# Will this change to a Trainium2 kernel pass its check?

The kernel runs 3 model parts in a row (unet, rnnt, qwen05) on the 8 cores of one Trainium2 chip. It is written with Tile and Bass and kept as a source tree under src/, which a build step joins into one file. The check builds it, runs it in the instruction-level simulator with the race detector on, and compares the outputs with a reference. The source before the change passes.

## The change

~~~diff
--- a/src/common/arena.py
+++ b/src/common/arena.py
@@ -5,8 +5,8 @@
 KB = 1024
 SIZE = 207 * KB + 512
 REGIONS = {
-    "consts": (0, 1.75),
-    "tables": (1.75, 11.25),
+    "consts": (0, 2),
+    "tables": (2, 11.25),
     "unet out": (11.25, 12.5),
     "unet weights": (12.5, 27.5),
     "rnnt rows": (12.5, 15.25),
@@ -28,6 +28,7 @@
     "zeros": (162, 164),
     "unet more": (164, 165.5),
     "angles": (205, 207.5),
+    "qwen scales": (205, 206.25),
     "qwen slots": (162, 190),
 }
 class Arena:
--- a/src/common/consts.py
+++ b/src/common/consts.py
@@ -8,6 +8,7 @@
         self.ident = put("ident", [128, 128], BF16)
         self.groups = put("groups", [80, 80], F32)
         self.neg_half = put("neg_half", [128, 1], F32)
+        self.ones = put("ones", [2, 128], BF16)
         self.centers, self.scratch = put("centers", [80, 80], F32), put("scratch", [1, 8], F32)
         self.looks = {name: put(f"look_{name}", [1, 8], F32) for name in ("act", "dve", "pool")}
         g = k.nc.gpsimd
@@ -15,6 +16,7 @@
             g.memset(t[:], 0.0)
         g.memset(self.ident32[:], 1.0)
         g.memset(self.neg_half[:], -0.5)
+        g.memset(self.ones[:], 1.0)
         g.affine_select(out=self.ident32[:], in_=self.ident32[:], pattern=[[-1, 128]], compare_op=ALU.is_equal, fill=0.0, base=0, channel_multiplier=1)
         g.tensor_copy(self.ident[:], self.ident32[:])
         wide = self.groups[:].rearrange("p (g i) -> p g i", i=20)
--- a/src/qwen05/config.py
+++ b/src/qwen05/config.py
@@ -14,6 +14,7 @@
 WARM = (0, 6, 2, 0)
 ROW, MIX, PART, LANES = 0, 1, 2, 4
 OUT = 8
+SCALE = 9
 FIRST = 640
 X = 3
 MASKED = -(2.0**100)
--- a/src/qwen05/heads.py
+++ b/src/qwen05/heads.py
@@ -25,7 +25,7 @@
         k, p, h, norm = self.k, self.p, self.h, self.norm
         for line, n in h.ready if self.behind else ():
             s.pe.wait(line, n)
-        steps = {(0, False): 1, (1, True): 2} if norm else {}
+        steps = {(0, False): 1, (1, False): 2, (2, False): 3} if norm else {}
         if norm:
             norm.step(s, 0)
         def beside(s, step, late):
--- a/src/qwen05/norm.py
+++ b/src/qwen05/norm.py
@@ -9,62 +9,101 @@
         self.k, self.p, self.h, self.gain, self.bank = k, p, h, gain, bank
     def uses(self):
         k, h, psum = self.k, self.h, self.k.arena.over(self.bank)
-        return dict(pe=[h.h, k.c.ident, *psum], act=[h.bank, h.sq, h.norm, h.h], dve=[h.bank, h.norm, h.h, self.p.cols, *psum], pool=[h.norm, k.c.neg_half])
+        return dict(
+            pe=[h.h, h.split, k.c.ident, *psum], act=[h.bank, h.sq, h.norm, h.h], dve=[h.bank, h.norm, h.split, h.h, self.p.cols, *psum],
+            pool=[h.norm, k.c.neg_half])
     def step(self, s, step):
-        v, h, n = self.k.nc.vector, self.h, self.h.norm
+        nc, v, h, n = self.k.nc, self.k.nc.vector, self.h, self.h.norm
+        ps = self.k.arena.banks(self.bank)
         if step == 0:
+            s.dve.wait(s.pe, s.pe.n)
             s.act.wait(s.pe, s.pe.n)
-            s.dve.wait(s.act, s.act.up(self.k.nc.scalar.activation(
-                out=h.sq[h.span, :], in_=h.both, func=ACTF.Square, scale=cf.C**-0.5, accum_out=n[h.span, 0:1])))
+            self.rows = [(s.dve, s.dve.up(v.tensor_copy(h.h[:, 0 : cf.WIDE], h.x[0]))), (s.act, s.act.up(nc.scalar.copy(h.h[:, cf.WIDE :], h.x[1])))]
+            s.act.wait(s.dve, self.rows[0][1])
+            self.squares = s.act.up(nc.scalar.activation(out=h.sq[h.span, :], in_=h.both, func=ACTF.Square, scale=cf.C**-0.5, accum_out=n[h.span, 0:1]))
+        elif step == 1:
+            for line, count in self.rows:
+                s.pe.wait(line, count)
+            s.dve.wait(s.pe, s.pe.up(turn.blocks(self.k, ps, [h.h[:, t * 128 : t * 128 + 128] for t in range(cf.KT)], cf.ROWS)))
+            turned = turn.view(ps, 128, cf.KT * cf.ROWS).rearrange("p (k s) -> p k s", s=cf.ROWS)
+            gain = self.p.gains[:, self.gain, :].unsqueeze(2).broadcast_to([128, cf.KT, cf.ROWS])
+            s.finished(s.dve, s.dve.up(v.tensor_tensor(out=h.cols[:], in0=turned, in1=gain, op=ALU.mult)), h.cols)
+        elif step == 2:
+            s.dve.wait(s.act, self.squares)
             for b in range(2):
                 s.dve.up(v.tensor_copy(n[h.rows[b], 1:2], n[h.rows[1 - b], 0:1]))
             s.dve.own()
             s.pool.wait(s.dve, s.dve.up(v.tensor_scalar(
                 out=n[h.span, 2:3], in0=n[h.span, 0:1], scalar1=n[h.span, 1:2], scalar2=cf.EPS, op0=ALU.add, op1=ALU.add)))
             self.rooted = roots.inverse(self.k, s, n[h.span, 3:4], n[h.span, 2:3], h.span.start)
-        elif step == 1:
+        elif step == 3:
             s.dve.wait(s.pool, self.rooted)
-            s.act.wait(s.pool, self.rooted)
-            scale = [n[rows, 3:4] for rows in h.rows]
-            self.scaled = [(s.dve, s.dve.up(v.tensor_scalar_mul(h.h[:, 0 : cf.WIDE], h.x[0], scale[0])))]
-            self.scaled.append((s.act, s.act.up(self.k.nc.scalar.activation(out=h.h[:, cf.WIDE :], in_=h.x[1], func=ACTF.Copy, scale=scale[1]))))
-        elif step == 2:
-            for line, count in self.scaled:
-                s.pe.wait(line, count)
-            ps = self.k.arena.banks(self.bank)
-            s.dve.wait(s.pe, s.pe.up(turn.blocks(self.k, ps, [h.h[:, t * 128 : t * 128 + 128] for t in range(cf.KT)], cf.ROWS)))
-            ps = turn.view(ps, 128, cf.KT * cf.ROWS).rearrange("p (k s) -> p k s", s=cf.ROWS)
-            gain = self.p.gains[:, self.gain, :].unsqueeze(2).broadcast_to([128, cf.KT, cf.ROWS])
-            s.finished(s.dve, s.dve.up(v.tensor_tensor(out=h.cols[:], in0=ps, in1=gain, op=ALU.mult)), h.cols)
+            mine = h.rows[0]
+            split(self.k, s, h.split[mine, :], n[mine, 3:4], ps, self.k.c.ident[mine, mine])
+            s.finished(s.dve, s.dve.up(v.tensor_copy(h.scale_row[:], turn.view(ps, 2, cf.ROWS))), h.scale_row)
     def send(self):
         send(self.k, self.h)
-def send(k, h, hold=False):
-    k.x.gather([(h.lane + cf.ROW, h.ht[:].rearrange("p r k s -> p r (k s)"), h.cols[:].rearrange("p k s -> p (k s)"))], "R p f -> S p R f", hold)
-def first(k, p, rows, work):
-    nc, v, n, twice = k.nc, k.nc.vector, work.w, slice(0, cf.C - cf.FIRST)
-    psum = k.arena.over(2)
-    pe = [rows, work.scaled, k.c.ident, *psum, *k.arena.over(cf.X)]
-    with order.section(k, dict(pool=[n]), act=[rows, work.sq, n], pe=pe, dve=[rows, work.sq, work.scaled, n, p.cols, *psum], pool=[n, k.c.neg_half]) as s:
-        s.act.up(nc.scalar.activation(out=work.sq[:, twice.stop :], in_=rows[:, twice.stop :], func=ACTF.Square, scale=cf.C**-0.5, accum_out=n[:, 0:1]))
-        s.dve.up(v.scalar_tensor_tensor(out=work.sq[:, twice], in0=rows[:, twice], scalar=2.0 / cf.C, in1=rows[:, twice], op0=ALU.mult, op1=ALU.mult, accum_out=n[:, 1:2]))
-        s.dve.wait(s.act, s.act.n)
+def split(k, s, parts, root, bank, ident):
+    v = k.nc.vector
+    s.dve.wait(s.dve, s.dve.up(v.tensor_copy(parts[:, 0:1], root)))
+    s.pe.wait(s.dve, s.dve.up(v.tensor_tensor(out=parts[:, 1:2], in0=root, in1=parts[:, 0:1], op=ALU.subtract)))
+    s.dve.wait(s.pe, s.pe.up(k.nc.tensor.transpose(turn.view(bank, 2, root.shape[0]), parts, ident)))
+def columns(h):
+    return h.lane + cf.ROW, h.ht[:].rearrange("p r k s -> p r (k s)"), h.cols[:].rearrange("p k s -> p (k s)")
+def row(h):
+    return cf.SCALE + h.g, h.scales[:], h.scale_row[:]
+def send(k, h):
+    k.x.gather([columns(h), row(h)], "R p f -> S p R f")
+def spread(k, s, h, bank):
+    ps = k.arena.banks(bank)[:, 0 : cf.HALF]
+    mm = k.nc.tensor.matmul(ps, lhsT=k.c.ones[:], rhs=h.scales[:].rearrange("p r s -> p (r s)"), start=True, stop=True)
+    s.act.wait(s.pe, s.pe.up(mm))
+    return s.act.up(k.nc.scalar.copy(h.scale[:], ps))
+class First(order.Stage):
+    BANK = 2
+    def __init__(self, k, p, rows, work):
+        self.k, self.p, self.x, self.work = k, p, rows, work
+    def uses(self):
+        k, p, x, work, n = self.k, self.p, self.x, self.work, self.work.w
+        psum = k.arena.over(self.BANK)
+        return dict(
+            act=[x, work.sq, n], pe=[x, p.split, k.c.ident, *psum, *k.arena.over(cf.X)], dve=[x, work.sq, n, p.split, p.cols, *psum],
+            pool=[n, k.c.neg_half])
+    def emit(self, s, copies):
+        k, p, x, work, n = self.k, self.p, self.x, self.work, self.work.w
+        nc, v, ps, twice = k.nc, k.nc.vector, k.arena.banks(self.BANK), slice(0, cf.C - cf.FIRST)
+        tiles = [x[:, t * 128 : t * 128 + 128] for t in range(cf.FIRST // 128)]
+        s.pe.wait(s.dve, copies[0])
+        turn.blocks(k, ps, tiles[0:2], 64)
+        s.pe.wait(s.act, copies[1])
+        turned = s.pe.up(turn.blocks(k, ps, tiles[2:], 64, 128))
+        s.dve.wait(s.dve, copies[0])
+        s.dve.up(v.scalar_tensor_tensor(out=work.sq[:, twice], in0=x[:, twice], scalar=2.0 / cf.C, in1=x[:, twice], op0=ALU.mult, op1=ALU.mult, accum_out=n[:, 1:2]))
+        s.act.wait(s.dve, copies[0])
+        s.act.wait(s.act, copies[1])
+        squares = s.act.up(nc.scalar.activation(out=work.sq[:, twice.stop :], in_=x[:, twice.stop :], func=ACTF.Square, scale=cf.C**-0.5, accum_out=n[:, 0:1]))
+        s.dve.wait(s.pe, turned)
+        columns = turn.view(ps, 128, cf.FIRST // 2).rearrange("p (k s) -> p k s", s=64)
+        for h in p.halves:
+            for lo, hi in ((0, 5), (5, 7)):
+                gain = p.gains[:, 0, lo:hi].unsqueeze(2).broadcast_to([128, hi - lo, cf.ROWS])
+                done = s.dve.up(v.tensor_tensor(out=h.cols[:, lo:hi, :], in0=columns[:, 0 : hi - lo, 32 * h.g : 32 * h.g + 32], in1=gain, op=ALU.mult))
+            s.finished(s.dve, done, h.cols)
+        s.dve.wait(s.act, squares)
         s.dve.own()
         s.pool.wait(s.dve, s.dve.up(v.tensor_scalar(out=n[:, 2:3], in0=n[:, 0:1], scalar1=n[:, 1:2], scalar2=cf.EPS, op0=ALU.add, op1=ALU.add)))
         for h in p.halves:
             mine = k.c.ident[0:64, 32 * h.g : 32 * h.g + 32]
             for b, at, part in ((0, 0, slice(0, cf.WIDE)), (1, 0, slice(cf.WIDE, cf.FIRST)), (1, cf.FIRST - cf.WIDE, twice)):
                 out = h.x[b][:, at : at + part.stop - part.start]
-                s.pe.up(nc.tensor.matmul(out, lhsT=mine, rhs=rows[:, part], start=at == 0, stop=True, skip_group_check=True))
+                s.pe.up(nc.tensor.matmul(out, lhsT=mine, rhs=x[:, part], start=at == 0, stop=True, skip_group_check=True))
         s.dve.wait(s.pool, roots.inverse(k, s, n[:, 3:4], n[:, 2:3]))
-        s.pe.wait(s.dve, s.dve.up(v.tensor_scalar_mul(work.scaled[:], rows[:], n[:, 3:4])))
-        s.dve.wait(s.pe, s.pe.up(turn.blocks(k, k.arena.banks(2), [work.scaled[:, t * 128 : t * 128 + 128] for t in range(cf.FIRST // 128)], 64)))
-        ps = turn.view(k.arena.banks(2), 128, cf.FIRST // 2).rearrange("p (k s) -> p k s", s=64)
+        split(k, s, p.split[:], n[:, 3:4], ps, k.c.ident[0:64, 0:64])
         for h in p.halves:
-            for lo, hi in ((0, 5), (5, 7)):
-                gain = p.gains[:, 0, lo:hi].unsqueeze(2).broadcast_to([128, hi - lo, cf.ROWS])
-                done = s.dve.up(v.tensor_tensor(out=h.cols[:, lo:hi, :], in0=ps[:, 0 : hi - lo, 32 * h.g : 32 * h.g + 32], in1=gain, op=ALU.mult))
-            s.finished(s.dve, done, h.cols)
-    for h in p.halves:
-        send(k, h, hold=h.g == 1)
-    k.x.gather([(cf.OUT, p.out1[t][:], rows[16 * t : 16 * t + 16, :]) for t in range(4)], "R s c -> S (R s) c")
+            s.finished(s.dve, s.dve.up(v.tensor_copy(h.scale_row[:], turn.view(ps, 2, 64)[:, 32 * h.g : 32 * h.g + 32])), h.scale_row)
+    def send(self):
+        a, b = self.p.halves
+        self.k.x.gather([columns(a), row(a), row(b)], "R p f -> S p R f")
+        self.k.x.gather([columns(b)], "R p f -> S p R f", hold=True)
+        self.k.x.gather([(cf.OUT, self.p.out1[t][:], self.x[16 * t : 16 * t + 16, :]) for t in range(4)], "R s c -> S (R s) c")
 
--- a/src/qwen05/plan.py
+++ b/src/qwen05/plan.py
@@ -9,7 +9,7 @@
         self.gate, self.up = put(f"q{i}_wg", [128, 7, cf.HID], BF16), put(f"q{i}_wu", [128, 7, cf.HID], BF16)
         self.down = put(f"q{i}_wd", [128, 5, cf.C], BF16)
 class Half:
-    def __init__(self, k, put, first, shared, slots, g):
+    def __init__(self, k, put, first, shared, slots, scales, own, g):
         self.g, self.tiles, self.lane = g, (2 * g, 2 * g + 1), cf.LANES * g
         name = lambda n: f"q{'ab'[g]}_{n}"
         [self.bank], at = k.arena.over(cf.X), 2 * cf.ROWS * g
@@ -18,6 +18,8 @@
         self.h2 = put(name("h2"), [cf.ROWS, cf.C], BF16)
         self.h, self.cols = put(name("h"), [cf.ROWS, cf.C], BF16), put(name("cols"), [128, cf.KT, cf.ROWS], BF16)
         self.sq, self.norm = put(name("sq"), [128, cf.WIDE], BF16), put(name("norm"), [128, 4], F32)
+        self.split, self.scale_row = own(name("split"), [128, 2], BF16), own(name("scale_row"), [2, cf.ROWS], BF16)
+        self.scales, self.scale = scales(name("scales"), [2, 8, cf.ROWS], BF16), own(name("scale"), [128, cf.HALF], F32)
         self.ht = first(name("ht"), [128, 8, cf.KT, cf.ROWS], BF16)
         self.raw = [put(name(f"raw{i}"), [128, cf.HALF], BF16) for i in range(2)]
         self.t1 = [put(name(f"t1{i}"), [128, cf.HALF], BF16) for i in range(2)]
@@ -31,7 +33,7 @@
         self.part = [put(name(f"part{t}"), [128, cf.C], BF16) for t in range(2)]
         self.parts = [shared(name(f"parts{t}"), [128, cf.C], BF16) for t in range(2)]
         self.slots = [slots(name(f"slots{t}"), [128, cf.C], BF16) for t in range(2)]
-        self.shared = [self.ht, self.mixes, *self.parts, *self.slots]
+        self.shared = [self.ht, self.scales, self.mixes, *self.parts, *self.slots]
 class Plan:
     def __init__(self, k):
         put = k.arena.region("tables")
@@ -41,7 +43,7 @@
         self.bv = put("q_bv", [128, 2, 128], BF16)
         self.rows, self.cols = put("q_rows", [4 + 4 * cf.KT, 128], BF16), put("q_cols", [128, 4 + 4 * cf.KT], F32)
         self.gains = self.cols[:, 4:].rearrange("p (n t) -> p n t", t=cf.KT)
-        put = k.arena.region("angles")
+        own, put = put, k.arena.region("angles")
         self.angles = [put(f"q_angle{i}", [128, 4, 32], BF16) for i in range(2)]
         self.angles4 = [put(f"q_angle4{i}", [128, 4, 4, 32], BF16) for i in range(2)]
         places = [k.arena.region(f"qwen half {g}") for g in range(2)]
@@ -49,9 +51,10 @@
         self.p = [put(f"q_p{i}", [128, 512], BF16) for i in range(4)]
         self.pt = [put(f"q_pt{i}", [128, 512], BF16) for i in range(2)]
         self.sg = [put(f"q_sg{i}", [128, cf.HALF], F32) for i in range(2)]
-        others = [k.arena.region(f"qwen {name}") for name in ("first", "shared", "slots")]
+        others = [k.arena.region(f"qwen {name}") for name in ("first", "shared", "slots", "scales")]
         out = k.arena.region("rnnt out")
-        self.halves = [Half(k, place, *others, g) for g, place in enumerate(places)]
+        self.halves = [Half(k, place, *others, own, g) for g, place in enumerate(places)]
+        self.pre, self.split = [put(f"q_pre{i}", [128, cf.HALF], F32) for i in range(2)], own("q_split", [64, 2], BF16)
         self.out1 = [out(f"q_out1{t}", [128, cf.FIRST], BF16) for t in range(4)]
         self.shared = [*self.out1, *(t for h in self.halves for t in h.shared)]
 
--- a/src/qwen05/project.py
+++ b/src/qwen05/project.py
@@ -3,6 +3,8 @@
 from src.common import order
 from src.common.arena import BF16
 from src.qwen05 import config as cf
+from src.qwen05 import norm
+SCALE = 0
 ACTF = mybir.ActivationFunctionType
 def by_core(t):
     return t.rearrange("p (r i s) -> p r i s", r=8, i=2)
@@ -14,8 +16,9 @@
     def uses(self):
         k, p, h, w = self.k, self.p, self.h, self.w
         rope = [*h.raw, *h.t1, *h.t2, h.q, h.k, p.cos, p.sin]
-        pe = [w.q, w.k, w.v, h.ht, h.vt, p.perm, k.c.ident, *h.raw, *k.arena.over(2, 4, 6)]
-        return dict(pe=pe, act=[*h.raw, p.cols, h.vt, h.v, *k.arena.over(2, 6)], dve=[*k.arena.over(4), *rope])
+        pe = [w.q, w.k, w.v, h.ht, h.vt, h.scales, p.perm, k.c.ident, k.c.ones, *h.raw, *k.arena.over(SCALE, 2, 4, 6)]
+        act, dve = [*h.raw, *p.pre, p.cols, h.v, h.scale, *k.arena.over(SCALE, 2)], [*k.arena.over(2, 4, 6), *p.pre, h.scale, h.vt, *rope]
+        return dict(pe=pe, act=act, dve=dve)
     def emit(self, s):
         k, p, h, w = self.k, self.p, self.h, self.w
         nc, v, pairs, at = k.nc, k.nc.vector, k.arena.pairs, slice(h.g * cf.HALF, (h.g + 1) * cf.HALF)
@@ -35,18 +38,20 @@
         raw = []
         for j, wt in enumerate((w.q, w.k)):
             ps = qk[:, j, 0 : cf.HALF]
-            s.act.wait(s.pe, s.pe.up(product(ps, wt, gate=j == 0)))
+            done = s.pe.up(product(ps, wt, gate=j == 0))
+            if j == 0:
+                s.dve.wait(s.act, norm.spread(k, s, h, SCALE))
+            s.dve.wait(s.pe, done)
+            s.act.wait(s.dve, s.dve.up(v.tensor_mul(p.pre[j][:], ps, h.scale[:])))
             bias = p.cols[:, 2 * w.layer + j : 2 * w.layer + j + 1]
-            raw.append(s.act.up(nc.scalar.activation(out=h.raw[j][:], in_=ps, func=ACTF.Identity, scale=1.0 if j else 0.125, bias=bias)))
+            raw.append(s.act.up(nc.scalar.activation(out=h.raw[j][:], in_=p.pre[j][:], func=ACTF.Identity, scale=1.0 if j else 0.125, bias=bias)))
+        for j in range(2):
             s.dve.wait(s.act, raw[j])
             s.dve.up(v.tensor_mul(h.t1[j][:], h.raw[j][:], p.cos[:, at]))
-            if j == 0:
-                continue
-            swap(0)
-            product(vt[:, 0 : cf.HALF], w.v, range(4))
-            swap(1)
-        s.act.wait(s.pe, s.pe.up(product(vt[:, 0 : cf.HALF], w.v, range(4, cf.KT))))
-        s.pe.wait(s.act, s.act.up(nc.scalar.copy(by_token(h.vt[:]), by_core(vt[:, 0 : cf.HALF]))))
+            swap(j)
+            done = product(vt[:, 0 : cf.HALF], w.v, range(4, cf.KT) if j else range(4))
+        s.dve.wait(s.pe, s.pe.up(done))
+        s.pe.wait(s.dve, s.dve.up(v.tensor_mul(by_token(h.vt[:]), by_core(vt[:, 0 : cf.HALF]), by_core(h.scale[:]))))
         for r in range(2):
             mm = nc.tensor.transpose(turned[:, r * 128 : r * 128 + 128], h.vt[:, r * 128 : r * 128 + 128], k.c.ident[:])
         s.act.wait(s.pe, s.pe.up(mm))
--- a/src/qwen05/up.py
+++ b/src/qwen05/up.py
@@ -2,7 +2,9 @@
 from src.common import matmul
 from src.common import order
 from src.qwen05 import config as cf
+from src.qwen05.norm import spread
 from src.qwen05.project import by_core, by_token
+SCALE = 2
 ACTF = mybir.ActivationFunctionType
 PAIRS = (2, 0, 3, 2, 0)
 class Up(order.Stage):
@@ -11,12 +13,15 @@
     def uses(self):
         k, p, h, w = self.k, self.p, self.h, self.w
         pairs = [k.arena.pairs[n] for n in set(PAIRS[self.tiles])]
-        parts = dict(pe=[w.gate, w.up, h.ht, *pairs], act=[*pairs, *p.sg], dve=[*pairs, *p.sg, h.hid])
+        parts = dict(pe=[w.gate, w.up, h.ht, *pairs], act=[*p.sg], dve=[*pairs, *p.sg, h.scale, h.hid])
+        if self.tiles.start == 0:
+            parts["pe"] += [h.scales, k.c.ones, *k.arena.over(SCALE)]
+            parts["act"] += [h.scale, *k.arena.over(SCALE)]
         for line, tensors in (self.norm.uses() if self.norm else {}).items():
             parts[line] = parts.get(line, []) + tensors
         return parts
     def emit(self, s):
-        k, p, h, w, norm = self.k, self.p, self.h, self.w, self.norm
+        k, p, h, w, norm, v = self.k, self.p, self.h, self.w, self.norm, self.k.nc.vector
         h.made = {}
         for m, at in enumerate(range(5)[self.tiles]):
             (lo, n), ps, sg = cf.HT[at], k.arena.pairs[PAIRS[at]], p.sg[at % 2]
@@ -26,17 +31,18 @@
             for b, wt in enumerate((w.gate, w.up)):
                 terms = ((wt[:, t, lo : lo + n], h.ht[:, :, t, :]) for t in range(cf.KT))
                 made.append(s.pe.up(matmul.accumulate(k, ps[0:n, b, 0 : cf.HALF], terms, gate=m == b == 0)))
-                if norm and m == 1 and b == 0:
-                    norm.step(s, 2)
-            if m >= 2:
-                s.act.wait(s.dve, h.made[at - 2])
-            s.act.wait(s.pe, made[0])
-            silu = s.act.up(k.nc.scalar.activation(out=sg[0:n, :], in_=ps[0:n, 0, 0 : cf.HALF], func=ACTF.Silu))
+                if at == b == 0:
+                    s.dve.wait(s.act, spread(k, s, h, SCALE))
+                if norm and b == 0:
+                    norm.step(s, (1, 3)[m])
+            s.dve.wait(s.pe, made[0])
+            s.act.wait(s.dve, s.dve.up(v.tensor_mul(sg[0:n, :], ps[0:n, 0, 0 : cf.HALF], h.scale[0:n, :])))
+            s.dve.wait(s.act, s.act.up(k.nc.scalar.activation(out=sg[0:n, :], in_=sg[0:n, :], func=ACTF.Silu)))
             if norm and m == 0:
-                norm.step(s, 1)
+                norm.step(s, 2)
+            s.dve.wait(s.dve, s.dve.up(v.tensor_mul(sg[0:n, :], sg[0:n, :], h.scale[0:n, :])))
             s.dve.wait(s.pe, made[1])
-            s.dve.wait(s.act, silu)
-            h.made[at] = s.dve.up(k.nc.vector.tensor_mul(by_token(h.hid[0:n, at, :]), by_core(sg[0:n, :]), by_core(ps[0:n, 1, 0 : cf.HALF])))
+            h.made[at] = s.dve.up(v.tensor_mul(by_token(h.hid[0:n, at, :]), by_core(sg[0:n, :]), by_core(ps[0:n, 1, 0 : cf.HALF])))
     def send(self):
         if self.norm:
             self.norm.send()
--- a/src/rnnt/config.py
+++ b/src/rnnt/config.py
@@ -9,6 +9,7 @@
 AHEAD = 76
 UP = 10
 EPS = 1e-5
-FILL = 8
+FILL = 6
+BY_DVE = 3
 VECTORS = (("b_in", 20), ("b_mup", 10), ("g_m", 5), ("b_m", 5))
 
--- a/src/rnnt/down.py
+++ b/src/rnnt/down.py
@@ -4,10 +4,10 @@
     pair = k.arena.pairs[0]
     return dict(pe=[p.w_down, p.hid, pair], dve=[pair, p.yrows], act=[pair, p.yrows])
 def emit(k, s, p, hid):
-    for line, n in hid:
-        s.pe.wait(line, n)
-    done = project.products(k, s, p.w_down, p.hid, cf.UP)
+    done = project.products(k, s, p.w_down, [p.hid[:, t, :] for t in range(cf.UP)], [range(cf.UP)], hid)
+    copies = []
     for b, (line, copy) in enumerate(((s.dve, k.nc.vector.tensor_copy), (s.act, k.nc.scalar.copy))):
         line.wait(s.pe, done[b])
-        line.up(copy(p.yrows[:, project.COLS[b]], project.rows(k)[b]))
+        copies.append(line.up(copy(p.yrows[:, project.COLS[b]], project.rows(k)[b])))
+    return copies
 
--- a/src/rnnt/layer.py
+++ b/src/rnnt/layer.py
@@ -12,14 +12,14 @@
     first.prepare(k, p)
 def steps(k, p, y, yrows, yout):
     return lstm.run(k, p, y, yrows, yout)
-def mlp(k, p, yrows):
+def mlp(k, p, yrows, behind):
     project.seed(k, p, yrows)
     parts = {}
-    for uses in (project.uses(k, p), up.uses(k, p), down.uses(k, p), dict(pe=[p.w_in])):
+    for uses in (project.uses(k, p), up.uses(k, p), down.uses(k, p), dict(pe=[p.w_in]), behind.uses()):
         for line, tensors in uses.items():
             parts[line] = parts.get(line, []) + tensors
-    with order.section(k, **parts) as s:
+    with order.section(k, dict(pool=[p.w]), **parts) as s:
         project.emit(k, s, p)
         fill.emit(k, k.arena.banks(6), p.w_in, cf.FILL)
-        down.emit(k, s, p, up.emit(k, s, p))
+        behind.emit(s, down.emit(k, s, p, up.emit(k, s, p)))
 
--- a/src/rnnt/lstm.py
+++ b/src/rnnt/lstm.py
@@ -34,8 +34,8 @@
 def run(k, p, x, xrows, copy):
     nc, v, a, psum = k.nc, k.nc.vector, k.nc.scalar, k.arena.over(*cf.BANKS)
     work = [*p.sig, *p.cand, *p.out, p.cell]
-    dve = [*work, *p.fc, *p.ig, p.trail, xrows]
-    with order.section(k, pe=[p.w_in, x, p.w_back, p.trail, *psum], act=[*work, *psum], dve=dve) as s:
+    dve = [*work, *p.fc, *p.ig, p.trail[1], xrows]
+    with order.section(k, pe=[p.w_in, x, p.w_back, p.trail[1], *psum], act=[*work, *psum], dve=dve) as s:
         opened, states, ready, read = [], [], [[]], 0
         for g in range(2):
             for mm in drive(k, p, g, x):
@@ -45,7 +45,7 @@
             ready[0].append(s.pe.up(last))
         for n in range(cf.STEPS):
             if n:
-                state, done = (lambda t: p.trail[:, t, n * 16 - 16 : n * 16]), []
+                state, done = (lambda t: p.trails[t][:, n * 16 - 16 : n * 16]), []
                 for known, tiles in enumerate(cf.GROUPS):
                     s.pe.wait(s.dve, states[known])
                     for g in range(2):
@@ -64,7 +64,7 @@
             for g, tiles in enumerate(cf.GROUPS):
                 count, ps = len(tiles), gates(k, g)[:, :, n * 16 : n * 16 + 16]
                 sig, cand, out, fc, ig = (x[g][:] for x in (p.sig, p.cand, p.out, p.fc, p.ig))
-                cell, trail = (x[:, tiles[0] : tiles[-1] + 1, :] for x in (p.cell, p.trail))
+                cell, trail = p.cell[:, tiles[0] : tiles[-1] + 1, :], p.trail[g]
                 s.act.wait(s.pe, ready[n][g])
                 sigmoids = s.act.up(a.activation(out=sig, in_=ps[:, 0 : 3 * count, :], func=ACTF.Sigmoid))
                 tanh = read = s.act.up(a.activation(out=cand, in_=ps[:, 3 * count :, :], func=ACTF.Tanh))
@@ -76,5 +76,6 @@
                 s.act.wait(s.dve, s.dve.up(v.tensor_add(cell, fc, ig)))
                 s.dve.wait(s.act, s.act.up(a.activation(out=out, in_=cell, func=ACTF.Tanh)))
                 states.append(s.dve.up(v.tensor_mul(trail[:, :, n * 16 : n * 16 + 16], sig[:, 2 * count :, :], out)))
+        s.finished(s.dve, states[0], p.trail[0])
     return opened
 
--- a/src/rnnt/plan.py
+++ b/src/rnnt/plan.py
@@ -1,5 +1,5 @@
 from src.common.arena import BF16, F32
-from src.rnnt.config import GROUPS, VECTORS
+from src.rnnt.config import GROUPS, ROWS, VECTORS
 COUNT = sum(n for _, n in VECTORS)
 class Plan:
     def __init__(self, k):
@@ -16,13 +16,14 @@
         put = k.arena.region("rnnt work")
         state = k.arena.region("rnnt state")
         self.state0, self.cell, self.seed = state("r_state0", [128, 80], BF16), state("r_cell", [128, 5, 16], F32), state("r_seed", [128, 20], BF16)
-        group = lambda name, n=1: [put(f"r_{name}{g}", [128, n * len(tiles), 16], F32) for g, tiles in enumerate(GROUPS)]
+        group = lambda name, n=1, width=16, dtype=F32: [put(f"r_{name}{g}", [128, n * len(tiles), width], dtype) for g, tiles in enumerate(GROUPS)]
         self.sig, self.cand, self.out, self.fc, self.ig = group("sig", 3), group("cand"), group("out"), group("fc"), group("ig")
-        self.trail = put("r_trail", [128, 5, 64], BF16)
+        self.trail = group("trail", 1, ROWS, BF16)
         self.stats, self.mv, self.w = put("r_stats", [64, 2, 6], F32), put("r_mv", [64, 2], F32), put("r_w", [64, 8], F32)
         self.hn, self.h = put("r_hn", [64, 640], BF16), put("r_h", [128, 5, 64], BF16)
         self.sq, self.scaled = put("r_sq", [64, 640], BF16), put("r_scaled", [64, 640], BF16)
         self.hid = put("r_hid", [128, 10, 64], BF16)
+        self.trails = [t[:, i, :] for t in self.trail for i in range(t.shape[1])]
         at, self.col = 0, {}
         for name, n in VECTORS:
             self.col[name] = self.cols[:, at : at + n]
--- a/src/rnnt/project.py
+++ b/src/rnnt/project.py
@@ -17,19 +17,22 @@
         for b, out in enumerate(rows(k)):
             add(k, out, k.c.ident[0 : cf.ROWS, 0 : cf.ROWS], x[0 : cf.ROWS, COLS[b]], start=True)
         s.pe.up(bias(k, p, 0))
-def products(k, s, w, x, tiles):
-    done = []
-    for b, out in enumerate(rows(k)):
-        for t in range(tiles):
-            mm = add(k, out, x[:, t, :], w[:, t, COLS[b]])
-        done.append(s.pe.up(mm))
+def products(k, s, w, x, groups, ready=None):
+    for n, tiles in enumerate(groups):
+        done = []
+        for b, out in enumerate(rows(k)):
+            for t in tiles:
+                if ready and b == 0:
+                    s.pe.wait(*ready[t])
+                mm = add(k, out, x[t], w[:, t, COLS[b]])
+            done.append(s.pe.up(mm))
     return done
 def uses(k, p):
     pair = k.arena.pairs[0]
-    return dict(pe=[p.w_o, p.trail, pair], act=[pair, p.w, p.hn], dve=[pair, p.stats, p.mv, p.w, p.hn], pool=[p.w, k.c.neg_half])
+    return dict(pe=[p.w_o, *p.trail, pair], act=[pair, p.w, p.hn], dve=[pair, p.stats, p.mv, p.w, p.hn], pool=[p.w, k.c.neg_half])
 def emit(k, s, p):
     v, outs = k.nc.vector, rows(k)
-    for b, done in enumerate(products(k, s, p.w_o, p.trail, cf.KT)):
+    for b, done in enumerate(products(k, s, p.w_o, p.trails, cf.GROUPS)):
         s.dve.wait(s.pe, done)
         s.dve.up(v.bn_stats(out=p.stats[:, b, :], in_=outs[b]))
     s.dve.own()
--- a/src/rnnt/up.py
+++ b/src/rnnt/up.py
@@ -5,20 +5,24 @@
 from src.rnnt import project
 ALU, ACTF = mybir.AluOpType, mybir.ActivationFunctionType
 def uses(k, p):
-    psum = k.arena.over(2, 4, 6)
-    return dict(pe=[p.hn, p.h, p.w_up, p.bias, k.c.ident, *psum], act=[p.cols, p.hid, *psum], dve=[p.cols, p.h, p.hid, *psum], pool=[])
+    psum = k.arena.over(2, 3, 4, 6)
+    return dict(pe=[p.hn, p.h, p.w_up, p.bias, k.c.ident, *psum], act=[p.cols, p.h, p.hid, *psum], dve=[p.cols, p.h, p.hid, *psum], pool=[])
 def emit(k, s, p):
     nc, v, banks, n = k.nc, k.nc.vector, k.arena.banks, cf.ROWS
     tiles = [p.hn[:, t * 128 : t * 128 + 128] for t in range(cf.KT)]
     for line in (s.dve, s.act):
         s.pe.wait(line, line.n)
-    s.dve.wait(s.pe, s.pe.up(turn.blocks(k, banks(2), tiles, n)))
+    for bank, lo, hi, line in ((2, 0, cf.BY_DVE, s.dve), (3, cf.BY_DVE, cf.KT, s.act)):
+        line.wait(s.pe, s.pe.up(turn.blocks(k, banks(bank), tiles[lo:hi], n)))
+        for t in range(lo, hi):
+            ps, gain, bias = turn.view(banks(bank), 128, cf.KT * n)[:, (t - lo) * n : (t - lo) * n + n], p.col["g_m"][:, t : t + 1], p.col["b_m"][:, t : t + 1]
+            if line is s.dve:
+                line.up(v.tensor_scalar(out=p.h[:, t, :], in0=ps, scalar1=gain, scalar2=bias, op0=ALU.mult, op1=ALU.add))
+            else:
+                line.up(nc.scalar.activation(out=p.h[:, t, :], in_=ps, func=ACTF.Identity, scale=gain, bias=bias))
     project.bias(k, p, 1)
-    ps = turn.view(banks(2), 128, cf.KT * n)
-    for t in range(cf.KT):
-        s.dve.up(v.tensor_scalar(
-            out=p.h[:, t, :], in0=ps[:, t * n : t * n + n], scalar1=p.col["g_m"][:, t : t + 1], scalar2=p.col["b_m"][:, t : t + 1], op0=ALU.mult, op1=ALU.add))
-    s.pe.wait(s.dve, s.dve.n)
+    for line in (s.dve, s.act):
+        s.pe.wait(line, line.n)
     taken = []
     for m in range(cf.UP):
         ps, bias = banks(4 + m % 4)[:, m // 4 * n : m // 4 * n + n], p.col["b_mup"][:, m : m + 1]
@@ -32,5 +36,5 @@
         else:
             inst = v.tensor_scalar(out=p.hid[:, m, :], in0=ps, scalar1=bias, scalar2=0.0, op0=ALU.add, op1=ALU.max)
         taken.append((line, line.up(inst)))
-    return taken[-2:]
+    return taken
 
--- a/src/schedule.py
+++ b/src/schedule.py
@@ -69,9 +69,10 @@
         send(qwen_load.gate(k, w[0], 0, 0, 3) + rnnt_load.fourth(k, r) + qwen_load.projections(k, w[0], 0) + qwen_load.gate(k, w[0], 0, 3), gates)
         k.table("Exp")
         qwen_tables.vectors(k, q)
-        rnnt_layer.mlp(k, r, u.yrows)
+        columns = qwen_norm.First(k, q, r.yrows, r)
+        rnnt_layer.mlp(k, r, u.yrows, columns)
         k.x.arrive(hold=True)
-        qwen_norm.first(k, q, r.yrows, r)
+        columns.send()
         qwen_layer.run(k, q, w, in_qwen)
         k.behind_sends()
         for h in q.halves:
~~~

## Review

The diff moves the boundary of the regions consts and tables in src/common/arena.py and adds a region "qwen scales" at 205 KB beside "angles". This look reads that file: how are regions placed, and which others overlap these spans?

~~~text
$ cat -n src/common/arena.py | sed -n '1,80p'
1	from concourse import mybir
2	F32, BF16 = mybir.dt.float32, mybir.dt.bfloat16
3	BYTES = {F32: 4, BF16: 2}
4	BANK = 512
5	KB = 1024
6	SIZE = 207 * KB + 512
7	REGIONS = {
8	    "consts": (0, 1.75),
9	    "tables": (1.75, 11.25),
10	    "unet out": (11.25, 12.5),
11	    "unet weights": (12.5, 27.5),
12	    "rnnt rows": (12.5, 15.25),
13	    "qwen first": (15.25, 22.5),
14	    "rnnt weights": (27.5, 109),
15	    "unet gathers": (54, 62),
16	    "unet convs": (62, 68.5),
17	    "qwen weights 1": (27.5, 70.5),
18	    "qwen half 0": (70.75, 97.75),
19	    "qwen shared": (97.75, 109),
20	    "qwen half 1": (109, 141.5),
21	    "unet work": (109, 145.5),
22	    "rnnt work": (109, 141.5),
23	    "rnnt vectors": (145.5, 151.5),
24	    "rnnt state": (165.5, 166.25),
25	    "rnnt out": (22.5, 27.5),
26	    "unet slots": (151.75, 161.75),
27	    "qwen weights 0": (162, 205),
28	    "zeros": (162, 164),
29	    "unet more": (164, 165.5),
30	    "angles": (205, 207.5),
31	    "qwen slots": (162, 190),
32	}
33	class Arena:
34	    def __init__(self, tc):
35	        self.nc = tc.nc
36	        self.slab = self.nc.alloc_sbuf_tensor("arena", [128, SIZE], mybir.dt.uint8)
37	        self.base = self.nc.sbuf_base - SIZE
38	        sizes = {0: 2, 2: 1, 3: 1, 4: 2, 6: 2}
39	        self.psum = {n: self.nc.alloc_psum_tensor(f"banks{n}", [128, count, BANK], F32) for n, count in sizes.items()}
40	        self.pairs = {n // 2: self.psum[n] for n in (0, 4, 6)}
41	    def banks(self, n):
42	        return self.psum[n][:, 0, :] if n in self.psum else self.psum[n - 1][:, 1, :]
43	    def over(self, *banks):
44	        return [t for n, t in self.psum.items() if not banks or {n, n + t.shape[1] - 1} & set(banks)]
45	    def region(self, name):
46	        return Region(self, *(int(kb * KB) for kb in REGIONS[name]))
47	class Region:
48	    def __init__(self, arena, at, end):
49	        self.arena, self.at, self.end = arena, at, end
50	    def __call__(self, name, shape, dtype):
51	        size = BYTES[dtype]
52	        for n in shape[1:]:
53	            size *= n
54	        at, self.at = self.at, self.at + -(-size // 32) * 32
55	        assert at % 32 == 0 and self.at <= self.end, (name, self.at / KB, self.end / KB)
56	        return self.arena.nc.alloc_sbuf_tensor_at(name, list(shape), dtype, offset=self.arena.base + at)
~~~

The arena places tiles by fixed offsets and asserts that each offset is a multiple of 32 and stays within the region's end; "qwen scales" lies inside "angles". From the names in the diff (region, angles, shared, halves, shared tiles) this grep asks: who places tiles in these regions, and who uses angles and the shared lists?

~~~text
$ grep -rnE 'region\(|angles|\.shared|hold_until|zeros|out1|\.scales|\.scale_row|\.finished\(|def finished|def own|gather\(' src
src/qwen05/down.py:27:                    s.finished(line, line.up(copy(h.part[i][:, cols[b]], ps[:, b, 0 : cf.WIDE])), h.part[i])
src/qwen05/norm.py:38:            s.finished(s.dve, s.dve.up(v.tensor_tensor(out=h.cols[:], in0=ps, in1=gain, op=ALU.mult)), h.cols)
src/qwen05/norm.py:42:    k.x.gather([(h.lane + cf.ROW, h.ht[:].rearrange("p r k s -> p r (k s)"), h.cols[:].rearrange("p k s -> p (k s)"))], "R p f -> S p R f", hold)
src/qwen05/norm.py:66:            s.finished(s.dve, done, h.cols)
src/qwen05/norm.py:69:    k.x.gather([(cf.OUT, p.out1[t][:], rows[16 * t : 16 * t + 16, :]) for t in range(4)], "R s c -> S (R s) c")
src/qwen05/tables.py:28:def angles(k, p):
src/qwen05/tables.py:30:    dve = [*p.angles, *p.angles4, p.cos, p.sin, *psum]
src/qwen05/tables.py:31:    with order.section(k, pe=[k.c.ident, *p.angles4, *psum], dve=dve) as s:
src/qwen05/tables.py:32:        for n, (src, wide, out, signs) in enumerate(((p.angles[0], p.angles4[0], p.cos, (1, 1)), (p.angles[1], p.angles4[1], p.sin, (-1, 1)))):
src/qwen05/plan.py:5:        put = k.arena.region(f"qwen weights {i}")
src/qwen05/plan.py:34:        self.shared = [self.ht, self.mixes, *self.parts, *self.slots]
src/qwen05/plan.py:37:        put = k.arena.region("tables")
src/qwen05/plan.py:44:        put = k.arena.region("angles")
src/qwen05/plan.py:45:        self.angles = [put(f"q_angle{i}", [128, 4, 32], BF16) for i in range(2)]
src/qwen05/plan.py:46:        self.angles4 = [put(f"q_angle4{i}", [128, 4, 4, 32], BF16) for i in range(2)]
src/qwen05/plan.py:47:        places = [k.arena.region(f"qwen half {g}") for g in range(2)]
src/qwen05/plan.py:52:        others = [k.arena.region(f"qwen {name}") for name in ("first", "shared", "slots")]
src/qwen05/plan.py:53:        out = k.arena.region("rnnt out")
src/qwen05/plan.py:55:        self.out1 = [out(f"q_out1{t}", [128, cf.FIRST], BF16) for t in range(4)]
src/qwen05/plan.py:56:        self.shared = [*self.out1, *(t for h in self.halves for t in h.shared)]
src/qwen05/fold.py:20:                s.finished(line, line.up(copy(self.rows[:, cols[b]], h.x[b])), self.rows)
src/qwen05/fold.py:25:                self.k.x.gather([(h.lane + (cf.ROW, cf.MIX)[i], h.slots[i][:], self.rows[16 * i : 16 * i + 16, :])], "R s c -> S (R s) c")
src/qwen05/load.py:34:    return loads + [whole(t, ins[n][:, :].rearrange("(i p) c -> p i c", p=128)) for t, n in zip(p.angles, ("cos", "sin"))]
src/qwen05/heads.py:38:            s.finished(s.dve, done[3 - 2 * t], h.mix[t])
src/schedule.py:36:        qwen_tables.angles(k, q)
src/schedule.py:52:            k.rows(1, enumerate(q.out1))
src/schedule.py:57:    with tc.manual_schedule(), k.x.open(u.shared + q.shared):
src/common/arena.py:28:    "zeros": (162, 164),
src/common/arena.py:30:    "angles": (205, 207.5),
src/common/arena.py:45:    def region(self, name):
src/common/order.py:12:    def own(self):
src/common/order.py:20:    def finished(self, line, n, *tensors):
src/common/consts.py:6:        put = k.arena.region("consts")
src/common/exchange.py:17:    def gather(self, moves, pattern, hold=False):
src/common/groupnorm.py:32:        s.finished(dve, last, h)
src/common/groupnorm.py:35:    s.finished(s.act, n, h)
src/rnnt/lstm.py:63:                s.finished(s.dve, s.dve.up(v.tensor_copy(copy[:], xrows[:])), copy)
src/rnnt/plan.py:6:        put = k.arena.region("rnnt weights")
src/rnnt/plan.py:10:        put = k.arena.region("rnnt vectors")
src/rnnt/plan.py:14:        put = k.arena.region("rnnt rows")
(60 lines in all)
~~~

The grep showed src/qwen05/tables.py:28-31 using the angles, src/schedule.py:36 calling it, gather and finished in src/common/exchange.py:17 and order.py:20. This look at exchange.py asks: how does gather number lanes and semaphores?

~~~text
$ cat -n src/common/exchange.py | sed -n '1,80p'
1	from contextlib import contextmanager
2	GROUPS = [list(range(8))]
3	RING, LANES = 3, 11
4	class Exchange:
5	    def __init__(self, k):
6	        self.k, self.rounds = k, []
7	    @contextmanager
8	    def open(self, outs):
9	        with self.k.tc.collective(replica_groups=GROUPS, shared_outs=[t[:] for t in outs], sems=RING + LANES) as self.cc:
10	            yield
11	            for i in range(max(0, len(self.rounds) - RING), len(self.rounds)):
12	                self.read(i)
13	    def read(self, i):
14	        sources = self.rounds[i]
15	        count = self.k.nc.gpsimd.remote_dma_broadcast_local_sem_inc * len(sources)
16	        self.cc.wait_inc(self.cc.sems[i % RING], count, acquire_for_writing=sources, block_collective=True)
17	    def gather(self, moves, pattern, hold=False):
18	        self.round(moves, hold, repeat=pattern)
19	    def scatter(self, moves, pattern):
20	        self.round(moves, rearrange=pattern)
21	    def round(self, moves, hold=False, **pattern):
22	        n, lanes = len(self.rounds), {}
23	        if n >= RING:
24	            self.read(n - RING)
25	        self.rounds.append([src for _, _, src in moves])
26	        for lane, dst, src in moves:
27	            sem, into = self.cc.sems[RING + lane], lanes.setdefault(lane, [0, []])
28	            into[0] += self.cc.remote_dma_broadcast_einops(dst, src, remote_sem=sem, local_sem=self.cc.sems[n % RING], **pattern)
29	            into[1].append(dst)
30	        self.last = lanes
31	        if hold is not None:
32	            self.arrive(hold)
33	    def arrive(self, hold):
34	        for lane, (count, dsts) in self.last.items():
35	            self.cc.wait_inc(self.cc.sems[RING + lane], count, acquire=dsts, block_collective=hold)
~~~

The same grep pointed to finished at src/common/order.py:20 and own at line 12, which the changed norm and rnnt code call. This look asks what section opens, how up, wait and own count, and what finished releases inside a section.

~~~text
$ cat -n src/common/order.py | sed -n '1,80p'
1	from contextlib import contextmanager
2	class Line:
3	    def __init__(self, tc, engine, name):
4	        self.engine, self.sem, self.n = engine, tc.alloc_semaphore(name), 0
5	    def up(self, inst):
6	        inst.then_inc(self.sem, 1)
7	        self.n += 1
8	        return self.n
9	    def wait(self, other, n):
10	        if n > 0:
11	            self.engine.wait_ge(other.sem, n)
12	    def own(self):
13	        self.wait(self, self.n)
14	class Lines:
15	    def __init__(self, tc):
16	        nc = tc.nc
17	        self.pe, self.act, self.dve = Line(tc, nc.tensor, "pe"), Line(tc, nc.scalar, "act"), Line(tc, nc.vector, "dve")
18	        self.pool = Line(tc, nc.gpsimd, "pool")
19	        self.early = []
20	    def finished(self, line, n, *tensors):
21	        self.early.append((line, n, tensors))
22	def look(k, name, tensors):
23	    nc, t = k.nc, k.c.looks[name]
24	    for out in [t, *tensors]:
25	        at = out[0:1, out.shape[1] - 1 : out.shape[1]] if out is not t else t[0:1, 0:1]
26	        if name == "act":
27	            nc.scalar.copy(at, t[0:1, 4:5])
28	        else:
29	            (nc.vector if name == "dve" else nc.gpsimd).memset(at, 0.0)
30	@contextmanager
31	def section(k, early={}, **uses):
32	    done, lines = {}, k.lines
33	    lines.early = []
34	    for name in uses:
35	        getattr(lines, name).n = 0
36	    with k.tc.tile_critical(done=done):
37	        for name in sorted(set(uses) - {"pe"}) if "pe" in uses else ():
38	            uses[name] = [*uses[name], k.c.looks[name]]
39	            look(k, name, early.get(name, ()))
40	        yield lines
41	        for line, n, tensors in [(getattr(lines, e), getattr(lines, e).n, t) for e, t in uses.items()] + lines.early:
42	            done.setdefault((line.sem, n), []).extend(t[:] for t in tensors)
43	def joined(k, *stages):
44	    uses = {}
45	    for stage in stages:
46	        for line, tensors in stage.uses().items():
47	            uses[line] = uses.get(line, []) + tensors
48	    with section(k, **uses) as s:
49	        for stage in stages:
50	            stage.emit(s)
51	    for stage in stages:
52	        stage.send()
53	class Stage:
54	    def __init__(self, k):
55	        self.k = k
56	    def uses(self):
57	        return {}
58	    def send(self):
59	        pass
60	class Table(Stage):
61	    def __init__(self, k, func):
62	        self.k, self.func = k, func
63	    def emit(self, s):
64	        self.k.table(self.func)
~~~

The grep placed k.x.open, the angles call and the k.rows call on q.out1 in src/schedule.py. The diff edits its lines 72 and 74. This look asks which stage order the kernel runs, and where the angles are consumed in it.

~~~text
$ cat -n src/schedule.py | sed -n '1,80p'
1	from src.common import fill
2	from src.common.kernel import Kernel
3	from src.qwen05 import config as qwen_config
4	from src.qwen05 import layer as qwen_layer
5	from src.qwen05 import load as qwen_load
6	from src.qwen05 import norm as qwen_norm
7	from src.qwen05 import plan as qwen_plan
8	from src.qwen05 import tables as qwen_tables
9	from src.rnnt import layer as rnnt_layer
10	from src.rnnt import load as rnnt_load
11	from src.rnnt import plan as rnnt_plan
12	from src.unet import layer as unet_layer
13	from src.unet import load as unet_load
14	from src.unet import plan as unet_plan
15	def run(tc, ins, outs):
16	    k = Kernel(tc, ins, outs)
17	    u, r, q = unet_plan.Plan(k), rnnt_plan.Plan(k), qwen_plan.Plan(k)
18	    w = [qwen_plan.Weights(k, i) for i in range(2)]
19	    send, beside = k.stream.send, k.stream.beside
20	    def in_unet(stage):
21	        if stage == "conv1":
22	            send(unet_load.second(k, u) + [by_sp] + rnnt_load.w_in(k, r, 1, 2))
23	            beside(values + rnnt_load.first(k, r))
24	            qwen_tables.fixed(k, q)
25	        elif stage == "norm3":
26	            rnnt_layer.prepare(k, r)
27	        elif stage == "conv2":
28	            send(rnnt_load.w_in(k, r, 2, 5))
29	            beside(qwen_load.vectors(k, q))
30	        elif stage == "heads":
31	            send(unet_load.fourth(k, u) + rnnt_load.second(k, r)[:1])
32	        elif stage == "residual":
33	            send(rnnt_load.second(k, r)[1:] + rnnt_load.third(k, r))
34	    def ahead():
35	        calls = rnnt_layer.ahead(k, r)
36	        qwen_tables.angles(k, q)
37	        gates.append(k.stream.opened)
38	        return calls, [r.w_back, r.state0, *k.arena.over(4)]
39	    def in_qwen(i, stage):
40	        if stage == "start":
41	            fill.run(k, k.arena.pairs[2], r.w_in, qwen_config.FILL)
42	        elif i == 0 and stage == "project b":
43	            send(qwen_load.up(k, w[0], 0))
44	        elif i == 0 and stage == "up a":
45	            send(qwen_load.down(k, w[0], 0) + qwen_load.projections(k, w[1], 1))
46	        elif i == 0 and stage == "up b":
47	            send(qwen_load.gate(k, w[1], 1))
48	        elif i == 1 and stage == "project a":
49	            send(qwen_load.mixed(k, w[1], 1, 0) + qwen_load.mixed(k, w[1], 1, 1))
50	        elif i == 1 and stage == "project b":
51	            send(qwen_load.up(k, w[1], 1))
52	            k.rows(1, enumerate(q.out1))
53	            k.store(0, u.slots, range(3))
54	        elif i == 1 and stage == "up a":
55	            send(qwen_load.down(k, w[1], 1))
56	            k.store(0, u.slots, range(3, 6))
57	    with tc.manual_schedule(), k.x.open(u.shared + q.shared):
58	        send(unet_load.first(k, u) + rnnt_load.w_in(k, r, 0, 1))
59	        beside(unet_load.rows(k, u)[1])
60	        by_sp, alike, values = unet_load.third(k, u)
61	        beside(alike)
62	        k.table("Silu")
63	        gates = []
64	        unet_layer.run(k, u, in_unet, ahead)
65	        send(qwen_load.mixed(k, w[0], 0, 0) + qwen_load.mixed(k, w[0], 0, 1), gates * 2)
66	        k.table("Sigmoid")
67	        gates = rnnt_layer.steps(k, r, u.y, u.yrows, u.yout)
68	        unet_layer.send(k, u)
69	        send(qwen_load.gate(k, w[0], 0, 0, 3) + rnnt_load.fourth(k, r) + qwen_load.projections(k, w[0], 0) + qwen_load.gate(k, w[0], 0, 3), gates)
70	        k.table("Exp")
71	        qwen_tables.vectors(k, q)
72	        rnnt_layer.mlp(k, r, u.yrows)
73	        k.x.arrive(hold=True)
74	        qwen_norm.first(k, q, r.yrows, r)
75	        qwen_layer.run(k, q, w, in_qwen)
76	        k.behind_sends()
77	        for h in q.halves:
78	            k.rows(2, zip(h.tiles, h.slots), k.nc.scalar if h.g else None)
~~~

order.py, exchange.py and schedule.py gave their answers: 11 lanes follow 3 ring semaphores, lanes SCALE 9 and 10 are the last two, angles run before the rnnt steps. The hazards are: lane 9 or 10 shared with unet, scales over angles, tables overflowing, PSUM bank clashes, lost waits in First, early pool. This look at src/qwen05/plan.py asks whether tables fits the added tiles and where pre lies.

~~~text
$ cat -n src/qwen05/plan.py | sed -n '1,60p'
1	from src.common.arena import BF16, F32
2	from src.qwen05 import config as cf
3	class Weights:
4	    def __init__(self, k, i):
5	        put = k.arena.region(f"qwen weights {i}")
6	        self.layer = i
7	        self.q, self.k, self.v = (put(f"q{i}_w{n}", [128, 7, 128], BF16) for n in "qkv")
8	        self.o = put(f"q{i}_wo", [128, 7, cf.C], BF16)
9	        self.gate, self.up = put(f"q{i}_wg", [128, 7, cf.HID], BF16), put(f"q{i}_wu", [128, 7, cf.HID], BF16)
10	        self.down = put(f"q{i}_wd", [128, 5, cf.C], BF16)
11	class Half:
12	    def __init__(self, k, put, first, shared, slots, g):
13	        self.g, self.tiles, self.lane = g, (2 * g, 2 * g + 1), cf.LANES * g
14	        name = lambda n: f"q{'ab'[g]}_{n}"
15	        [self.bank], at = k.arena.over(cf.X), 2 * cf.ROWS * g
16	        self.span, self.rows = slice(at, at + 2 * cf.ROWS), [slice(at + cf.ROWS * b, at + cf.ROWS * (b + 1)) for b in range(2)]
17	        self.both, self.x = k.arena.banks(cf.X)[self.span, 0 : cf.WIDE], [k.arena.banks(cf.X)[x, 0 : cf.WIDE] for x in self.rows]
18	        self.h2 = put(name("h2"), [cf.ROWS, cf.C], BF16)
19	        self.h, self.cols = put(name("h"), [cf.ROWS, cf.C], BF16), put(name("cols"), [128, cf.KT, cf.ROWS], BF16)
20	        self.sq, self.norm = put(name("sq"), [128, cf.WIDE], BF16), put(name("norm"), [128, 4], F32)
21	        self.ht = first(name("ht"), [128, 8, cf.KT, cf.ROWS], BF16)
22	        self.raw = [put(name(f"raw{i}"), [128, cf.HALF], BF16) for i in range(2)]
23	        self.t1 = [put(name(f"t1{i}"), [128, cf.HALF], BF16) for i in range(2)]
24	        self.t2 = [put(name(f"t2{i}"), [128, cf.HALF], BF16) for i in range(2)]
25	        self.q, self.k = put(name("q"), [128, cf.HALF], BF16), put(name("k"), [128, cf.HALF], BF16)
26	        self.vt, self.v = put(name("vt"), [128, cf.HALF], BF16), put(name("v"), [128, 2, 128], BF16)
27	        self.soft = put(name("soft"), [128, 4, 4], F32)
28	        self.mix = [put(name(f"mix{t}"), [128, 128], BF16) for t in range(2)]
29	        self.mixes, self.mixt = shared(name("mixes"), [cf.ROWS, 8, 128], BF16), put(name("mixt"), [128, 7, cf.ROWS], BF16)
30	        self.hid = put(name("hid"), [128, 5, cf.HALF], BF16)
31	        self.part = [put(name(f"part{t}"), [128, cf.C], BF16) for t in range(2)]
32	        self.parts = [shared(name(f"parts{t}"), [128, cf.C], BF16) for t in range(2)]
33	        self.slots = [slots(name(f"slots{t}"), [128, cf.C], BF16) for t in range(2)]
34	        self.shared = [self.ht, self.mixes, *self.parts, *self.slots]
35	class Plan:
36	    def __init__(self, k):
37	        put = k.arena.region("tables")
38	        self.mask, self.perm = put("q_mask", [128, 128], BF16), put("q_perm", [128, 128], BF16)
39	        self.same, self.fold = put("q_same", [128, 16], F32), put("q_fold", [128, 2, cf.ROWS], BF16)
40	        self.cos, self.sin = put("q_cos", [128, cf.T], BF16), put("q_sin", [128, cf.T], BF16)
41	        self.bv = put("q_bv", [128, 2, 128], BF16)
42	        self.rows, self.cols = put("q_rows", [4 + 4 * cf.KT, 128], BF16), put("q_cols", [128, 4 + 4 * cf.KT], F32)
43	        self.gains = self.cols[:, 4:].rearrange("p (n t) -> p n t", t=cf.KT)
44	        put = k.arena.region("angles")
45	        self.angles = [put(f"q_angle{i}", [128, 4, 32], BF16) for i in range(2)]
46	        self.angles4 = [put(f"q_angle4{i}", [128, 4, 4, 32], BF16) for i in range(2)]
47	        places = [k.arena.region(f"qwen half {g}") for g in range(2)]
48	        put = places[1]
49	        self.p = [put(f"q_p{i}", [128, 512], BF16) for i in range(4)]
50	        self.pt = [put(f"q_pt{i}", [128, 512], BF16) for i in range(2)]
51	        self.sg = [put(f"q_sg{i}", [128, cf.HALF], F32) for i in range(2)]
52	        others = [k.arena.region(f"qwen {name}") for name in ("first", "shared", "slots")]
53	        out = k.arena.region("rnnt out")
54	        self.halves = [Half(k, place, *others, g) for g, place in enumerate(places)]
55	        self.out1 = [out(f"q_out1{t}", [128, cf.FIRST], BF16) for t in range(4)]
56	        self.shared = [*self.out1, *(t for h in self.halves for t in h.shared)]
~~~

exchange.py takes lane numbers from its callers through gather, scatter and round, and the cut list of the earlier grep ended before src/unet. This look asks which lanes src/unet uses in its moves.

~~~text
$ grep -rnE 'region\(|\.x\.|gather|scatter|lane|LANE|shared|round\(|angles|c\.ident|neg_half|send\(' src/unet
src/unet/layer.py:23:def send(k, p):
src/unet/layer.py:24:    leave.send(k, p)
src/unet/project.py:20:        pe=[p.qrows, k.c.ident, p.wqk, p.wk2, p.wq2, p.wv, p.mine, *every, *banks], act=[*banks, p.q, p.q2, p.k2, p.v, p.bq8, p.qcols],
src/unet/plan.py:5:        put = k.arena.region("unet weights")
src/unet/plan.py:10:        self.yout = k.arena.region("unet out")("u_yout", [96, 640], BF16)
src/unet/plan.py:11:        put = k.arena.region("unet convs")
src/unet/plan.py:14:        put = k.arena.region("unet work")
src/unet/plan.py:23:        gathers = (put, k.arena.region("unet gathers"))
src/unet/plan.py:24:        self.every = [[place(f"u_every{n}{t}", [128, 768], BF16) for t in range(5)] for n, place in enumerate(gathers)]
src/unet/plan.py:29:        self.p = [place(f"u_p{i}", [128, 768], BF16) for i, place in enumerate((put, put, k.arena.region("unet more")))]
src/unet/plan.py:35:        self.zeros = k.arena.region("zeros")("u_zeros", [128, 512], F32)
src/unet/plan.py:37:        self.slots = k.arena.region("unet slots")("u_slots", [96, 8, 640], BF16)
src/unet/plan.py:41:        self.shared = [*self.every[0], *self.every[1], self.resid_d, self.mixes, self.slots]
src/unet/leave.py:9:    pe, n = [p.mixes, p.last, p.mixt, p.wo, p.y, k.c.ident, *psum, *touched], cf.MINE
src/unet/leave.py:30:def send(k, p):
src/unet/leave.py:31:    k.x.gather([(cf.ROWS, p.slots[:], p.yout[:])], "R t c -> S t R c", hold=None)
src/unet/conv.py:7:            k.nc.tensor.matmul(pair[0:80, b, 0 : cf.HALF], lhsT=k.c.ident[0:80, 0:80], rhs=x[:, b * cf.HALF : (b + 1) * cf.HALF], start=True, stop=False)
src/unet/enter.py:5:    with order.section(k, pe=[p.xs, k.c.ident, pair]) as s:
src/unet/heads.py:22:    k.x.scatter([(cf.MIX, p.mixes[16 * t : 16 * t + 16, :, :], p.mix[t][:]) for t in range(6)], "R (S s) d -> S s R d")
src/unet/norms.py:16:def send(k, p, n, beside=lambda: None):
src/unet/norms.py:18:    k.x.gather([(cf.KT * x + t, out[:], p.h[x][t :: cf.KT, 0 : cf.T]) for t, out in enumerate(p.every[x])], "R p t -> S (R p) t")
src/unet/norms.py:24:    return order.section(k, dict(act=[h], pool=[p.w]), pe=[*small, *turned], dve=[*small, *source], pool=[p.w, k.c.neg_half], act=[p.w, *source])
src/unet/norms.py:26:    return open_section(k, p, [pair], out, [*conv.uses(w, h, pair)["pe"], p.pend[n], *([k.c.ident, x] if x else [])])
src/unet/norms.py:36:    with open_section(k, p, [pair, *p.pend], p.h[0], [*p.rows, k.c.ident]) as s:
src/unet/norms.py:43:    send(k, p, 0)
src/unet/norms.py:49:    send(k, p, 1)
src/unet/norms.py:54:    send(k, p, 2, beside)
src/unet/norms.py:59:    k.x.scatter([(cf.RESID, p.resid_d[:, :], p.res[:])], "R c S t -> S (R c) t")
~~~

plan.py showed tables holding mask to cols before the added tiles, and unet sends on lanes KT*x+t, cf.RESID, cf.MIX and cf.ROWS, at src/unet/norms.py:18 and 59 among others. This look reads norms.py: which of these gathers and scatters hold the queue, and which order do they take before RESID?

~~~text
$ cat -n src/unet/norms.py | sed -n '1,62p'
1	from concourse import mybir
2	from src.common import columns
3	from src.common import fill
4	from src.common import groupnorm
5	from src.common import order
6	from src.common import turn
7	from src.unet import config as cf
8	from src.unet import conv
9	from src.unet import project
10	ACTF = mybir.ActivationFunctionType
11	BANKS = (2, 3)
12	def halves(t):
13	    return [t[:, 0 : cf.HALF], t[:, cf.HALF : cf.T]]
14	def banks(pair):
15	    return [pair[0:80, b, 0 : cf.HALF] for b in range(2)]
16	def send(k, p, n, beside=lambda: None):
17	    x = n % 2
18	    k.x.gather([(cf.KT * x + t, out[:], p.h[x][t :: cf.KT, 0 : cf.T]) for t, out in enumerate(p.every[x])], "R p t -> S (R p) t")
19	    beside()
20	    if cf.FILL[n]:
21	        fill.run(k, k.arena.pairs[2], p.zeros, cf.FILL[n])
22	def open_section(k, p, source, h, turned=()):
23	    small = [*p.norm, *k.arena.over(*BANKS), k.c.groups, k.c.centers]
24	    return order.section(k, dict(act=[h], pool=[p.w]), pe=[*small, *turned], dve=[*small, *source], pool=[p.w, k.c.neg_half], act=[p.w, *source])
25	def convolved(k, p, w, h, pair, n, out, x=None):
26	    return open_section(k, p, [pair], out, [*conv.uses(w, h, pair)["pe"], p.pend[n], *([k.c.ident, x] if x else [])])
27	def normed(k, s, p, w, h, pair, n, out, gain, bias, func, x=None):
28	    groupnorm.center(k, k.arena.banks(BANKS[0]), p.pend[n][:], start=True, stop=False)
29	    for b, done in enumerate(conv.emit(k, s, w, h, pair, x)):
30	        s.dve.wait(s.pe, done)
31	        groupnorm.stats(k, s, [banks(pair)[b]], p, b)
32	    groupnorm.run(k, s, banks(pair), out, halves(out), p, p.col[gain], p.col[bias], func, BANKS, pending=True)
33	def first(k, p):
34	    pair = k.arena.pairs[0]
35	    ps = turn.view(pair[:, 0, :], 80, cf.T)
36	    with open_section(k, p, [pair, *p.pend], p.h[0], [*p.rows, k.c.ident]) as s:
37	        groupnorm.stats(k, s, halves(ps), p)
38	        s.dve.wait(s.dve, columns.to_columns(k, s, p.cols[:], [rows[:] for rows in p.rows], BANKS[0]))
39	        s.dve.up(k.nc.vector.tensor_add(p.pend[0][:], p.col["b_c1c"], p.col["time"]))
40	        s.dve.up(k.nc.vector.tensor_copy(p.pend[1][:], p.col["b_c2c"]))
41	        s.dve.up(k.nc.vector.tensor_add(p.pend[2][:], p.col["b_c2c"], p.col["b_o"]))
42	        groupnorm.run(k, s, halves(ps), p.h[0], halves(p.h[0]), p, p.col["g_r1"], p.col["b_r1"], ACTF.Silu, BANKS)
43	    send(k, p, 0)
44	    with order.section(k, dve=[pair, p.x]) as s:
45	        s.dve.up(k.nc.vector.tensor_copy(p.x[:], ps))
46	def second(k, p, pair):
47	    with convolved(k, p, p.w1, p.every[0], pair, 0, p.h[1]) as s:
48	        normed(k, s, p, p.w1, p.every[0], pair, 0, p.h[1], "g_r2", "b_r2", ACTF.Silu)
49	    send(k, p, 1)
50	    project.zeros(k, p)
51	def third(k, p, pair, beside):
52	    with convolved(k, p, p.w2, p.every[1], pair, 1, p.h[0], p.x) as s:
53	        normed(k, s, p, p.w2, p.every[1], pair, 1, p.h[0], "g_at", "b_at", ACTF.Identity, p.x)
54	    send(k, p, 2, beside)
55	    with order.section(k, act=[pair, p.res, p.pend[2]]) as s:
56	        for b, part in enumerate(banks(pair)):
57	            out = p.res[:].rearrange("c r (n s) -> c n r s", s=16)[:, 3 * b : 3 * b + 3, :, :]
58	            s.act.up(k.nc.scalar.activation(out=out, in_=part.rearrange("c (n r s) -> c n r s", n=3, s=16), func=ACTF.Identity, bias=p.pend[2][:], scale=1.0))
59	    k.x.scatter([(cf.RESID, p.resid_d[:, :], p.res[:])], "R c S t -> S (R c) t")
~~~

The grep of src/unet names cf.RESID, cf.MIX, cf.ROWS and cf.KT without values, and resid_d without its readers; First in the diff uses constants of qwen05. This look asks for the lane values in the config files and the sizes T, HALF, KT that decide the fit of tables.

~~~text
$ grep -rnE 'resid_d|\bevery\b|^(RESID|KT|T|HALF|ROW|ROWS|MIX|C|WIDE|GROUPS|BANKS|HID|STEPS|HT|EPS|WARM|LANES|OUT)\b.*=|^ROW, |^RESID|^[A-Z, ]+ = [0-9]|def (blocks|view|inverse)' src
src/qwen05/config.py:1:T = 512
src/qwen05/config.py:2:C = 896
src/qwen05/config.py:3:KT = 7
src/qwen05/config.py:4:HALF = 256
src/qwen05/config.py:5:ROWS = 32
src/qwen05/config.py:6:WIDE = 448
src/qwen05/config.py:7:HEAD = 64
src/qwen05/config.py:8:HEADS = 7
src/qwen05/config.py:9:HID = 608
src/qwen05/config.py:10:HT = ((0, 128), (128, 128), (256, 128), (384, 128), (512, 96))
src/qwen05/config.py:11:EPS = 1e-6
src/qwen05/config.py:12:FILL = 6
src/qwen05/config.py:14:WARM = (0, 6, 2, 0)
src/qwen05/config.py:15:ROW, MIX, PART, LANES = 0, 1, 2, 4
src/qwen05/config.py:16:OUT = 8
src/qwen05/config.py:17:FIRST = 640
src/qwen05/config.py:18:X = 3
src/qwen05/layer.py:12:BANK = 2
src/qwen05/mixed.py:4:BANK = 1
src/common/turn.py:2:def blocks(k, bank, sources, width, at=0):
src/common/turn.py:8:def view(bank, rows, cols):
src/common/arena.py:4:BANK = 512
src/common/arena.py:5:KB = 1024
src/common/arena.py:6:SIZE = 207 * KB + 512
src/common/stream.py:3:RING = 4
src/common/stream.py:4:PIECE = 340_000
src/common/roots.py:2:def inverse(k, s, out, x, at=0):
src/common/exchange.py:2:GROUPS = [list(range(8))]
src/common/exchange.py:3:RING, LANES = 3, 11
src/common/groupnorm.py:4:EPS = 1e-6
src/rnnt/first.py:6:BANK = 0
src/rnnt/config.py:1:C = 640
src/rnnt/config.py:2:HALF = 320
src/rnnt/config.py:3:KT = 5
src/rnnt/config.py:4:SEQ = 16
src/rnnt/config.py:5:STEPS = 4
src/rnnt/config.py:6:ROWS = SEQ * STEPS
src/rnnt/config.py:7:GROUPS = ((0, 1), (2, 3, 4))
src/rnnt/config.py:8:BANKS = (3, 4, 5)
src/rnnt/config.py:9:AHEAD = 76
(73 lines in all)
~~~

norms.py sends every[1] on lanes up to KT*1+4 without hold and RESID last; the values in unet's config stayed cut off, so lanes stay open. In the diff's up.py spread writes bank SCALE 2, DVE waits for its ACT copy, and norm.step 1 has PE wait for the row copies of step 0. qwen05/layer.py:12 sets BANK 2: which stages carry a Norm, with which bank?

~~~text
$ cat -n src/qwen05/layer.py | sed -n '1,75p'
1	from src.common import fill
2	from src.common.order import Table, joined
3	from src.qwen05 import config as cf
4	from src.qwen05.down import Down
5	from src.qwen05.fold import Fold
6	from src.qwen05.heads import Heads
7	from src.qwen05.mixed import Mixed
8	from src.qwen05.norm import Norm
9	from src.qwen05.project import Project
10	from src.qwen05.up import Up
11	FIRST, LAST = slice(0, 3), slice(3, 5)
12	BANK = 2
13	def run(k, p, weights, during):
14	    a, b = p.halves
15	    during(0, "start")
16	    def warm(w, count):
17	        if count:
18	            fill.run(k, k.arena.pairs[0], w.v, count)
19	    for i, w in enumerate(weights):
20	        if i == 0:
21	            joined(k, Project(k, p, a, w), Heads(k, p, a, w, behind=True))
22	            during(i, "project a")
23	        else:
24	            warm(w, cf.WARM[0])
25	            joined(k, Project(k, p, a, w))
26	            during(i, "project a")
27	            joined(k, Fold(k, p, b), Heads(k, p, a, w, Norm(k, p, b, 2, BANK)))
28	            warm(w, cf.WARM[1])
29	        joined(k, Project(k, p, b, w))
30	        during(i, "project b")
31	        joined(k, Mixed(k, a, w), Heads(k, p, b, w, Norm(k, p, a, 2 * i + 1, BANK)))
32	        k.table("Silu")
33	        warm(w, cf.WARM[2])
34	        joined(k, Up(k, p, a, w, FIRST))
35	        during(i, "up a")
36	        joined(k, Mixed(k, b, w), Up(k, p, a, w, LAST, Norm(k, p, b, 2 * i + 1, BANK)), Down(k, a, w))
37	        warm(w, cf.WARM[3])
38	        joined(k, Up(k, p, b, w, FIRST))
39	        during(i, "up b")
40	        joined(k, Fold(k, p, a, last=i == 1), Up(k, p, b, w, LAST, None if i else Norm(k, p, a, 2, BANK)), Table(k, "Exp"), Down(k, b, w))
41	    for t in range(2):
42	        joined(k, Fold(k, p, b, last=True, tiles=(t,)))
~~~

layer.py showed that Up carries a Norm only with LAST tiles 3 and 4, while spread runs at tile 0 in FIRST, so that bank 2 clash is closed. Open are states[0] in the diff's rnnt/lstm.py hunk, bank 2 in heads and the beside steps, and the RESID lane. This look asks for those lines.

~~~text
$ grep -rnE 'states|RESID|beside\(s|in steps|over\([0-9]|swap|vt =|vt, |turned =|turned, |resid_d|s\.pe\.wait\(s\.act, raw' src
src/qwen05/norm.py:45:    psum = k.arena.over(2)
src/qwen05/tables.py:23:    v, psum = k.nc.vector, k.arena.over(7)
src/qwen05/tables.py:29:    nc, v, psum = k.nc, k.nc.vector, k.arena.over(6)
src/qwen05/project.py:17:        pe = [w.q, w.k, w.v, h.ht, h.vt, p.perm, k.c.ident, *h.raw, *k.arena.over(2, 4, 6)]
src/qwen05/project.py:18:        return dict(pe=pe, act=[*h.raw, p.cols, h.vt, h.v, *k.arena.over(2, 6)], dve=[*k.arena.over(4), *rope])
src/qwen05/project.py:22:        qk, swapped, vt = pairs[3], pairs[2], k.arena.banks(2)
src/qwen05/project.py:23:        turned = vt.bitcast(BF16)[:, 2 * cf.HALF : 3 * cf.HALF]
src/qwen05/project.py:30:        def swap(j):
src/qwen05/project.py:31:            s.pe.wait(s.act, raw[j])
src/qwen05/project.py:32:            s.dve.wait(s.pe, s.pe.up(nc.tensor.matmul(swapped[:, j, 0 : cf.HALF], lhsT=p.perm[:], rhs=h.raw[j][:], start=True, stop=True)))
src/qwen05/project.py:33:            s.dve.wait(s.dve, s.dve.up(v.tensor_mul(h.t2[j][:], swapped[:, j, 0 : cf.HALF], p.sin[:, at])))
src/qwen05/project.py:45:            swap(0)
src/qwen05/project.py:47:            swap(1)
src/qwen05/plan.py:26:        self.vt, self.v = put(name("vt"), [128, cf.HALF], BF16), put(name("v"), [128, 2, 128], BF16)
src/qwen05/mixed.py:12:        k, h, n, turned = self.k, self.h, cf.ROWS, self.k.arena.banks(BANK)
src/qwen05/mixed.py:13:        s.dve.wait(s.pe, s.pe.up(turn.blocks(k, turned, [h.mixes[:, r, :] for r in range(cf.HEADS)], n)))
src/qwen05/mixed.py:14:        s.pe.wait(s.dve, s.dve.up(k.nc.vector.tensor_copy(h.mixt[:].rearrange("p r t -> p (r t)"), turn.view(turned, 128, n * cf.HEADS))))
src/qwen05/heads.py:19:        psum, known = k.arena.over(0, 2, 4, 6), [x for f in p.halves[: h.g + 1] for x in (f.k, f.v)]
src/qwen05/heads.py:31:        def beside(s, step, late):
src/qwen05/heads.py:32:            if (step, late) in steps:
src/schedule.py:38:        return calls, [r.w_back, r.state0, *k.arena.over(4)]
src/common/stream.py:52:    def beside(self, loads):
src/common/attend.py:17:    scored, peaks, exps, turned, copied, inverse, mixed, done = ([None] * total for _ in range(8))
src/common/attend.py:40:        beside(s, step, False)
src/common/attend.py:68:        beside(s, step, True)
src/rnnt/lstm.py:39:        opened, states, ready, read = [], [], [[]], 0
src/rnnt/lstm.py:50:                    s.pe.wait(s.dve, states[known])
src/rnnt/lstm.py:61:            states = []
src/rnnt/lstm.py:78:                states.append(s.dve.up(v.tensor_mul(trail[:, :, n * 16 : n * 16 + 16], sig[:, 2 * count :, :], out)))
src/rnnt/up.py:8:    psum = k.arena.over(2, 4, 6)
src/unet/config.py:11:RESID, MIX, ROWS = 10, 5, 3
src/unet/layer.py:9:    def beside(stage):
src/unet/project.py:24:    turned = columns.to_columns(k, s, p.qcols[:], [p.qrows[:]], 2)
src/unet/project.py:63:    def beside(s, step, late):
src/unet/plan.py:38:        self.resid_d = k.nc.dram_tensor("u_resid_d", [640, 96], F32)
src/unet/plan.py:41:        self.shared = [*self.every[0], *self.every[1], self.resid_d, self.mixes, self.slots]
src/unet/leave.py:6:    k.nc.sync.dma_start(out=p.resid[:], in_=p.resid_d[:, :].rearrange("(k p) t -> p k t", p=128))
src/unet/leave.py:8:    nc, banks, psum = k.nc, k.arena.banks, k.arena.over(0, 2)
src/unet/norms.py:59:    k.x.scatter([(cf.RESID, p.resid_d[:, :], p.res[:])], "R c S t -> S (R c) t")
~~~

src/rnnt/lstm.py:61 empties states each step, so states[0] is the last step; RESID is lane 10; heads.py:19 covers bank 2. Open: whether h.cols of half 1, now written before arrive, overlies p.res, the source sent at norms.py:59 into resid_d, which leave.py:6 reads, and bank 2 in attend. What offsets and order do these lines give?

~~~text
$ grep -rnE '"u_|put = k.arena.region\("unet|attend\.[a-z]+\(|turned\[[a-z]|mixed\[[a-z]|for step|^(T|HALF|MINE|KT) = 7?[0-9]+$|KT, .*= 5' src
src/qwen05/config.py:1:T = 512
src/qwen05/config.py:3:KT = 7
src/qwen05/config.py:4:HALF = 256
src/qwen05/heads.py:36:        done = attend.run(k, s, self.items(), p.p, p.pt, h.soft, p.mask[:], scores, (4, 5), (2, 0), 0, 3, lambda n: n > 1, fill, beside)
src/common/attend.py:34:    for step in range(total + lag + 1):
src/common/attend.py:50:            turned[n] = s.pe.up(turn.blocks(k, bank, [p[n % len(p)][0:rows, r * 128 : r * 128 + 128] for r in range(tiles)], rows))
src/common/attend.py:54:            line.wait(s.pe, turned[n])
src/common/attend.py:65:                s.act.wait(s.pe, turned[n - len(p)])
src/common/attend.py:78:            mixed[n] = s.pe.up(matmul.accumulate(k, ps, ((pt[n % 2][:, r * rows : r * rows + rows], v) for r, v in enumerate(it.values))))
src/common/attend.py:79:            s.dve.wait(s.pe, mixed[n])
src/rnnt/config.py:2:HALF = 320
src/rnnt/config.py:3:KT = 5
src/unet/config.py:1:T = 768
src/unet/config.py:4:KT = 5
src/unet/config.py:5:HALF = 384
src/unet/config.py:8:MINE = 96
src/unet/plan.py:5:        put = k.arena.region("unet weights")
src/unet/plan.py:6:        self.wqk, self.wk2, self.wq2 = (put(f"u_w{n}", [128, 5, 128], BF16) for n in ("qk", "k2", "q2"))
src/unet/plan.py:7:        self.wv, self.bv = put("u_wv", [128, 5, 192], BF16), put("u_bv", [128, 192], BF16)
src/unet/plan.py:8:        self.wo = put("u_wo", [128, 5, 640], BF16)
src/unet/plan.py:9:        self.y, self.yrows = put("u_y", [128, 5, 96], BF16), put("u_yrows", [96, 640], BF16)
src/unet/plan.py:10:        self.yout = k.arena.region("unet out")("u_yout", [96, 640], BF16)
src/unet/plan.py:11:        put = k.arena.region("unet convs")
src/unet/plan.py:12:        self.w1, self.w2 = put("u_w1", [128, 3, 5, 80], BF16), put("u_w2", [128, 3, 5, 80], BF16)
src/unet/plan.py:13:        second = put("u_h1", [80, 784], BF16)
src/unet/plan.py:14:        put = k.arena.region("unet work")
src/unet/plan.py:15:        self.xs = put("u_xs", [128, 6, 80], BF16)
src/unet/plan.py:16:        self.rows = [put(f"u_rows{i}", [n, 80], BF16) for i, n in enumerate(cf.SPLIT)]
src/unet/plan.py:17:        self.qrows = put("u_qrows", [3, 128], BF16)
src/unet/plan.py:18:        self.cols, self.qcols = put("u_cols", [80, 10], F32), put("u_qcols", [128, 3], F32)
src/unet/plan.py:19:        self.bq8, self.pend = put("u_bq8", [128, 2], F32), [put(f"u_pend{i}", [80, 1], F32) for i in range(3)]
src/unet/plan.py:20:        self.stats, self.w = put("u_stats", [80, 2, 6], F32), put("u_w", [80, 16], F32)
src/unet/plan.py:21:        self.x = put("u_x", [80, 768], BF16)
src/unet/plan.py:22:        self.h = [put("u_h0", [80, 784], BF16), second]
src/unet/plan.py:24:        self.every = [[place(f"u_every{n}{t}", [128, 768], BF16) for t in range(5)] for n, place in enumerate(gathers)]
src/unet/plan.py:25:        self.res = put("u_res", [80, 8, 96], F32)
src/unet/plan.py:26:        self.mine = put("u_mine", [128, 5, 96], BF16)
src/unet/plan.py:27:        self.q, self.k = put("u_q", [128, 768], BF16), put("u_k", [128, 768], BF16)
src/unet/plan.py:28:        self.q2, self.k2, self.v = put("u_q2", [128, 96], BF16), put("u_k2", [128, 768], BF16), put("u_v", [128, 6, 192], BF16)
src/unet/plan.py:29:        self.p = [place(f"u_p{i}", [128, 768], BF16) for i, place in enumerate((put, put, k.arena.region("unet more")))]
(49 lines in all)
~~~

The lines gave u_h0, then every[0], then u_res in unet work; h.cols of half 1 spans 11776 to 12224 from 109 KB, below u_res. Heads.py:36 passes banks (2, 0) and lag 3; attend's inner waits were shown only in part, cf.SPLIT and the order of rnnt weights not at all.

## Verdict

1. The change sends unscaled columns with a two-part scale row, moves First into the rnnt mlp section, and splits the trail and the transposes. 2. Lanes: SCALE + g gives 9 and 10, inside LANES = 11 (exchange.py:3). Unet uses 9 (norms.py:18) and RESID 10 earlier; the ROWS arrive with hold (schedule.py:73) stands before the sends. Cross-core order is likely. 3. Memory: scales overlie the angles, which schedule.py:36 consumes before the steps. Tables, pre and scales fit. h.cols of half 1 starts at 4096+2048+2048+1792+1792 = 11776 and ends at 12224; u_res follows 960+256+64+32+32+96+64+64+1536+1568+7680 = 12352 bytes plus the u_rows tiles. So the earlier write misses the source that round n+3 releases (exchange.py:23-24). 4. Trail: lstm.py:61 empties states each step, so states[0] is the last step. 5. First: PE and DVE wait for copies; banks 2 and 3 are rewritten after copies[0] and copies[1], which follow their readers. 6. Up: spread at tile 0 lies in FIRST, Norm in LAST (layer.py:11, 34-40), so bank 2 is not shared there. 7. Heaviest risk: bank 2 in Heads (heads.py:36). Lag 3 likely puts mixes after norm steps 0 to 3; attend's waits were seen only in part. Open also: h.cols of half 0 over rnnt weights, though DVE follows all earlier PE work there. These are likely harmless.

Forecast: passes.

## The check

~~~text
tile_stack_unet_rnnt_qwen05.py: 47 modules, 1729 lines
Relative error of output 0 in the simulator: 2.669e-03
Relative error of output 1 in the simulator: 3.640e-03
Relative error of output 2 in the simulator: 4.202e-03
1 passed
~~~

## What the pass rests on

The check passed, with relative errors of 2.669e-03, 3.640e-03 and 4.202e-03. First now reads r.yrows inside the mlp section that writes them, where a section boundary stood before. This look at the changed norm.py asks which waits stand between the two copies and the PE, DVE and ACT reads.

~~~text
$ cat -n src/qwen05/norm.py | sed -n '60,109p'
60	    s.act.wait(s.pe, s.pe.up(mm))
61	    return s.act.up(k.nc.scalar.copy(h.scale[:], ps))
62	class First(order.Stage):
63	    BANK = 2
64	    def __init__(self, k, p, rows, work):
65	        self.k, self.p, self.x, self.work = k, p, rows, work
66	    def uses(self):
67	        k, p, x, work, n = self.k, self.p, self.x, self.work, self.work.w
68	        psum = k.arena.over(self.BANK)
69	        return dict(
70	            act=[x, work.sq, n], pe=[x, p.split, k.c.ident, *psum, *k.arena.over(cf.X)], dve=[x, work.sq, n, p.split, p.cols, *psum],
71	            pool=[n, k.c.neg_half])
72	    def emit(self, s, copies):
73	        k, p, x, work, n = self.k, self.p, self.x, self.work, self.work.w
74	        nc, v, ps, twice = k.nc, k.nc.vector, k.arena.banks(self.BANK), slice(0, cf.C - cf.FIRST)
75	        tiles = [x[:, t * 128 : t * 128 + 128] for t in range(cf.FIRST // 128)]
76	        s.pe.wait(s.dve, copies[0])
77	        turn.blocks(k, ps, tiles[0:2], 64)
78	        s.pe.wait(s.act, copies[1])
79	        turned = s.pe.up(turn.blocks(k, ps, tiles[2:], 64, 128))
80	        s.dve.wait(s.dve, copies[0])
81	        s.dve.up(v.scalar_tensor_tensor(out=work.sq[:, twice], in0=x[:, twice], scalar=2.0 / cf.C, in1=x[:, twice], op0=ALU.mult, op1=ALU.mult, accum_out=n[:, 1:2]))
82	        s.act.wait(s.dve, copies[0])
83	        s.act.wait(s.act, copies[1])
84	        squares = s.act.up(nc.scalar.activation(out=work.sq[:, twice.stop :], in_=x[:, twice.stop :], func=ACTF.Square, scale=cf.C**-0.5, accum_out=n[:, 0:1]))
85	        s.dve.wait(s.pe, turned)
86	        columns = turn.view(ps, 128, cf.FIRST // 2).rearrange("p (k s) -> p k s", s=64)
87	        for h in p.halves:
88	            for lo, hi in ((0, 5), (5, 7)):
89	                gain = p.gains[:, 0, lo:hi].unsqueeze(2).broadcast_to([128, hi - lo, cf.ROWS])
90	                done = s.dve.up(v.tensor_tensor(out=h.cols[:, lo:hi, :], in0=columns[:, 0 : hi - lo, 32 * h.g : 32 * h.g + 32], in1=gain, op=ALU.mult))
91	            s.finished(s.dve, done, h.cols)
92	        s.dve.wait(s.act, squares)
93	        s.dve.own()
94	        s.pool.wait(s.dve, s.dve.up(v.tensor_scalar(out=n[:, 2:3], in0=n[:, 0:1], scalar1=n[:, 1:2], scalar2=cf.EPS, op0=ALU.add, op1=ALU.add)))
95	        for h in p.halves:
96	            mine = k.c.ident[0:64, 32 * h.g : 32 * h.g + 32]
97	            for b, at, part in ((0, 0, slice(0, cf.WIDE)), (1, 0, slice(cf.WIDE, cf.FIRST)), (1, cf.FIRST - cf.WIDE, twice)):
98	                out = h.x[b][:, at : at + part.stop - part.start]
99	                s.pe.up(nc.tensor.matmul(out, lhsT=mine, rhs=x[:, part], start=at == 0, stop=True, skip_group_check=True))
100	        s.dve.wait(s.pool, roots.inverse(k, s, n[:, 3:4], n[:, 2:3]))
101	        split(k, s, p.split[:], n[:, 3:4], ps, k.c.ident[0:64, 0:64])
102	        for h in p.halves:
103	            s.finished(s.dve, s.dve.up(v.tensor_copy(h.scale_row[:], turn.view(ps, 2, 64)[:, 32 * h.g : 32 * h.g + 32])), h.scale_row)
104	    def send(self):
105	        a, b = self.p.halves
106	        self.k.x.gather([columns(a), row(a), row(b)], "R p f -> S p R f")
107	        self.k.x.gather([columns(b)], "R p f -> S p R f", hold=True)
108	        self.k.x.gather([(cf.OUT, self.p.out1[t][:], self.x[16 * t : 16 * t + 16, :]) for t in range(4)], "R s c -> S (R s) c")
~~~

The diff shows the copies in src/rnnt/down.py and the wait on copies[1] in First.emit of norm.py. To tell whether another wait orders the ACT copy before PE, this look asks which lines of src/rnnt write or read yrows, and in which region the tile lies.

~~~text
$ grep -rnE 'yrows|region\("rnnt rows|put\("r_(yrows|rows|xrows)' src
src/schedule.py:67:        gates = rnnt_layer.steps(k, r, u.y, u.yrows, u.yout)
src/schedule.py:72:        columns = qwen_norm.First(k, q, r.yrows, r)
src/schedule.py:73:        rnnt_layer.mlp(k, r, u.yrows, columns)
src/rnnt/down.py:5:    return dict(pe=[p.w_down, p.hid, pair], dve=[pair, p.yrows], act=[pair, p.yrows])
src/rnnt/down.py:11:        copies.append(line.up(copy(p.yrows[:, project.COLS[b]], project.rows(k)[b])))
src/rnnt/layer.py:13:def steps(k, p, y, yrows, yout):
src/rnnt/layer.py:14:    return lstm.run(k, p, y, yrows, yout)
src/rnnt/layer.py:15:def mlp(k, p, yrows, behind):
src/rnnt/layer.py:16:    project.seed(k, p, yrows)
src/rnnt/plan.py:11:        self.rows, self.cols = put("r_rows", [COUNT, 128], BF16), put("r_cols", [128, COUNT], F32)
src/rnnt/plan.py:14:        put = k.arena.region("rnnt rows")
src/rnnt/plan.py:15:        self.yrows = put("r_yrows", [64, 640], BF16)
src/unet/plan.py:9:        self.y, self.yrows = put("u_y", [128, 5, 96], BF16), put("u_yrows", [96, 640], BF16)
src/unet/leave.py:14:    with order.section(k, pe=pe, dve=[p.mixt, p.resid, p.y, p.yrows, *psum]) as s:
src/unet/leave.py:29:        s.dve.up(nc.vector.tensor_copy(p.yrows[:], turn.view(banks(1), n, cf.C)))
~~~

For the forecast this look in docs asks whether the race detector or another check comes first when a read on one engine overlaps an unordered write on another.

~~~text
$ grep -rnE '[Rr]ace ?[Cc]ondition|race detector|uninitialized|potentially conflicting' docs
(library or docs, not printed)
~~~

The lines show that norm.py:78 lets PE wait for copies[1], the ACT copy of down.py:11, while norm.py:83 lets ACT wait. The order of the two checks stays open. Without line 78 alone, does the kernel fail, and with which message?

The wait at norm.py:78 keeps PE from transposing columns of r.yrows before the ACT copy of down.py:11 has written columns 320 to 639. The other wait that First.emit gives PE before these transposes, at line 76, is for the DVE copy, and copies and transposes share one section. Without it PE goes on from tiles 0 and 1, which follow the DVE copy, to tiles 2 to 4 with no wait for the ACT copy, which itself waits for the last down product. PE should then read bytes that r.yrows has not written, in the region that the unet weights share.

~~~diff
--- a/src/qwen05/norm.py
+++ b/src/qwen05/norm.py
@@ -75,7 +75,6 @@
         tiles = [x[:, t * 128 : t * 128 + 128] for t in range(cf.FIRST // 128)]
         s.pe.wait(s.dve, copies[0])
         turn.blocks(k, ps, tiles[0:2], 64)
-        s.pe.wait(s.act, copies[1])
         turned = s.pe.up(turn.blocks(k, ps, tiles[2:], 64, 128))
         s.dve.wait(s.dve, copies[0])
         s.dve.up(v.scalar_tensor_tensor(out=work.sq[:, twice], in0=x[:, twice], scalar=2.0 / cf.C, in1=x[:, twice], op0=ALU.mult, op1=ALU.mult, accum_out=n[:, 1:2]))
~~~

The check should fail in the run: a PE transpose of r.yrows likely stops as a bad read, with "potentially conflicting with" a unet weight tensor, before the race detector reports its RaceCondition between PE and ACT.

~~~text
tile_stack_unet_rnnt_qwen05.py: 47 modules, 1728 lines
E   concourse.bass_interp.WorkerFailure: Worker process crashed during simulation: 1 (exit code 1), 2 (exit code 1), 3 (exit code 1), 4 (exit code 1), 5 (exit code 1), 6 (exit code 1), 7 (exit code 1), 8 (exit code 1)
E   Worker 1 raised RuntimeError: This instruction reads timed_kernel/r_yrows_192, but timed_kernel/u_wqk_120, which shares some of its bytes, wrote some of them last. On the chip the read gets timed_kernel/u_wqk_120's data there. This simulation keeps the two tensors in separate arrays, so it would get what timed_kernel/r_yrows_192's own array holds. (A tensor has an array of its own if a remote DMA names it and the run has two or more worker processes, if it is not an internal tile, and always under BASS_SIM_TILE_ARENA=0.) To read timed_kernel/r_yrows_192's data, move the write of timed_kernel/u_wqk_120 after this read. To read timed_kernel/u_wqk_120's data, read it through timed_kernel/u_wqk_120. If the kernel does not use those bytes, read only the part that timed_kernel/r_yrows_192 wrote, or write them through timed_kernel/r_yrows_192 first.
E   caused by RuntimeError: in instruction I-2134: OpDebugInfo(OpDebugInfoData { op_name: None, tensorizer_id: None, filename: Some("tile_stack_unet_rnnt_qwen05.py"), lineno: Some(386), bass_funcname: Some("common_turn__blocks"), kernel_name: Some("test_tile_stack_unet_rnnt_qwen05:timed_kernel"), 
E   (The other workers' errors are in this exception's `raised`, and on stderr.)
1 failed
~~~

## Why

First.emit in src/qwen05/norm.py shares a section with the src/rnnt/down.py copies that fill r.yrows. Before transposing tiles 2 to 4, PE waits for the DVE copy at line 76 and the ACT copy at line 78. Among the instructions of a tile_critical body, which order.section opens, Tile inserts no waits (docs/trainium-docs/programming-models/02-tile.md). With line 78 alone removed, the run failed in turn.blocks, reading r_yrows where u_wqk had last written some of the bytes. This bears out that wait; the runs do not isolate the scale lanes, bank 2 in Heads or the memory overlaps. To carry away: in both passing versions each of PE's reads of r.yrows stood behind the copies that write its columns, by a later section or explicit waits, and with the wait for the ACT copy removed a read met bytes last written through another tensor.

Read before the verdict: src/common/arena.py:1-80, src/common/exchange.py:1-80, src/common/order.py:1-80, src/schedule.py:1-80, src/qwen05/plan.py:1-60, src/unet/norms.py:1-62, src/qwen05/layer.py:1-75.
